# Will this change to a Trainium2 kernel pass its check?

The kernel runs 3 model parts in a row (gemma1b, dsv2, olmo1) on the 8 cores of one Trainium2 chip. It is written with Tile and Bass and kept as a source tree under src/, which a build step joins into one file. The check builds it, runs it in the instruction-level simulator with the race detector on, and compares the outputs with a reference. The source before the change passes.

## The change

~~~diff
--- a/src/common/exchange.py
+++ b/src/common/exchange.py
@@ -2,7 +2,7 @@
 from concourse.libnrt import get_dma_mask_from_physical, logical_to_physical_core_id, PhysicalAddress
 CHIP = [list(range(8))]
 class Round:
-    OPEN = 3
+    OPEN = 5
     def __init__(self, tc, into):
         self.tc, self.into, self.open = tc, into, []
     def __enter__(self):
--- a/src/dsv2/attn_out.py
+++ b/src/dsv2/attn_out.py
@@ -7,9 +7,9 @@
     a, z = (FIRST, OWN) if second else (0, FIRST)
     t = z - a
     parts, n = ((m.sums0, m.sums1), SPLIT) if second else ((m.sumsx,), TILES)
-    sq, out, root = (m.sqb, m.h2b, m.rsb) if second else (m.sqa, m.h2a, m.rsa)
-    banks, total = ((b[7], b[5]), b[6]) if second else ((b[0],), b[1])
-    uses = [*parts, m.x1, sq, root, out, m.y0a, c.ident, c.ones, c.gain, c.eps, total, *banks] + [m.hall2a, m.ha] * second
+    sq, outs, root = (m.sqb, (m.h2b0, m.h2b1), m.rsb) if second else (m.sqa, (m.h2a,), m.rsa)
+    banks, total = ((b[2], b[4]), b[5]) if second else ((b[0],), b[1])
+    uses = [*parts, m.x1, sq, root, *outs, m.y0a, c.ident, c.ones, c.gain, c.eps, total, *banks] + [m.hall2a, m.ha] * second
     with lanes.section("dsv2.attn_out", uses) as s:
         pe, act, dve = s.pe, s.act, s.dve
         s.warm()
@@ -28,8 +28,7 @@
             squared.append(act.up(norms.squares(nc, sq[:, tiles, :], m.x1[:, tiles, a:z])))
             nc.vector.wait_ge(dve.sem, x1)
             gains = norms.over_tokens(gain(c, "dsv2_g_m")[:, tiles], t)
-            sent = dve.up(nc.vector.tensor_tensor(out[:, tiles, :], m.x1[:, tiles, a:z], gains, ALU.mult))
-        s.free(dve, sent, out)
+            s.free(dve, dve.up(nc.vector.tensor_tensor(outs[i][:], m.x1[:, tiles, a:z], gains, ALU.mult)), outs[i])
         if second:
             s.free(dve, ffn_pack(nc, s, m), m.ha)
         for k in range(TILES):
--- a/src/dsv2/ffn.py
+++ b/src/dsv2/ffn.py
@@ -59,10 +59,9 @@
 def pack(nc, s, m):
     return s.dve.up(nc.vector.tensor_copy(m.ha[:].rearrange("p n (c t) -> p c n t", c=8), m.hall2a[:]))
 def pack_more(env, m):
-    for half, out in enumerate((m.hb0, m.hb1)):
-        with env.lanes.section("dsv2.pack_more", [m.hall2b, out]) as s:
-            tiles = slice(SPLIT * half, SPLIT * half + SPLIT)
-            s.dve.up(env.nc.vector.tensor_copy(out[:].rearrange("p n (c t) -> p c n t", c=8), m.hall2b[:, :, tiles, :]))
+    for arrived, out in ((m.hall2b0, m.hb0), (m.hall2b1, m.hb1)):
+        with env.lanes.section("dsv2.pack_more", [arrived, out]) as s:
+            s.dve.up(env.nc.vector.tensor_copy(out[:].rearrange("p n (c t) -> p c n t", c=8), arrived[:]))
 def lift_piece(env, m, first, last, split=0):
     nc, banks = env.nc, env.banks[:6] if split else env.banks[5 : 5 + min(3, last - first)]
     with env.lanes.section("dsv2.lift", [m.hb0, m.hb1, m.gate0, m.gate1, m.up0, m.up1, m.rootsb, m.act, m.hidb, *banks]) as s:
--- a/src/dsv2/plan.py
+++ b/src/dsv2/plan.py
@@ -46,13 +46,15 @@
     "sums1": (A + 27712, [128, 8, 8, 26], BF16),
     "x1": (A + 32480, [128, 16, 32], F32),
     "h2a": (A + 16352, [128, 16, 6], BF16),
-    "h2b": (A + 16544, [128, 16, 26], BF16),
+    "h2b0": (A + 16544, [128, 8, 26], BF16),
+    "h2b1": (A + 16960, [128, 8, 26], BF16),
     "rsa": (A + 13280, [128, 6], F32),
     "rsb": (A + 13312, [128, 26], F32),
     "rootsa": (CONST + 6112, [128, 8, 6], F32),
     "rootsb": (CONST + 2592, [128, 8, 26], F32),
     "hall2a": (A + 3328, [128, 8, 16, 6], BF16),
-    "hall2b": (A + 4864, [128, 8, 16, 26], BF16),
+    "hall2b0": (A + 4864, [128, 8, 8, 26], BF16),
+    "hall2b1": (A + 8192, [128, 8, 8, 26], BF16),
     "ha": (A + 17504, [128, 16, 48], BF16),
     "hb0": (A + 37088, [128, 8, 208], BF16),
     "hb1": (A + 40416, [128, 8, 208], BF16),
--- a/src/gemma1b/plan.py
+++ b/src/gemma1b/plan.py
@@ -65,7 +65,7 @@
     "partb": (A, [128, 8, 9, 16], BF16),
     "sumsa0": (A + 20544, [128, 8, 5, 32], BF16),
     "sumsa1": (A + 23104, [128, 8, 4, 32], BF16),
-    "sumsb": (A + 49792, [128, 8, 9, 16], BF16),
+    "sumsb": (W + 140800, [128, 8, 9, 16], BF16),
     "fold": (A + 11520, [128, 9, 32], F32),
     "fsq": (A + 12672, [128, 9, 32], BF16),
     "nat": (A + 20736, [128, 1152], BF16),
--- a/src/schedule.py
+++ b/src/schedule.py
@@ -112,7 +112,6 @@
         stream.gate()
         stream.batch(lifts[0])
         g_ffn.lift_waiting(env, g, 0, 1, 2)
-        warm.section(env, env.banks[7], 4)
         g_fold.start(env, g, 0)
         g_fold.start(env, g, 1)
         g_fold.finish(env, g, False, d.y0a)
@@ -140,7 +139,8 @@
     d_scores.run(env, d, g_ffn.lower_waiting(env, g))
 def dsv2_out(env, d, g, o):
     stream = env.stream
-    with Round(env.tc, [d.sumsx[:], d.sums0[:], d.sums1[:], d.hall2a[:], d.hall2b[:], g.sumsb[:], d.rootsa[:], d.rootsb[:]]) as r:
+    into = [d.sumsx[:], d.sums0[:], d.sums1[:], d.hall2a[:], d.hall2b0[:], d.hall2b1[:], d.rootsa[:], d.rootsb[:], g.sumsb[:]]
+    with Round(env.tc, into) as r:
         d_mix.start(env, d)
         r.scatter(0, d.partx[:])
         d_mix.products(env, d, 0)
@@ -150,12 +150,13 @@
         d_attn_out.run(env, d, False)
         r.gather(3, d.h2a[:])
         r.gather(6, d.rsa[:], "R p t -> S p R t")
+        d_attn_out.run(env, d, True)
+        r.gather(4, d.h2b0[:])
+        r.gather(5, d.h2b1[:])
+        r.gather(7, d.rsb[:], "R p t -> S p R t")
+        stream.sent(env.lanes)
         g_ffn.leave_lower(env, g)
-        r.scatter(5, g.partb[:])
-        d_attn_out.run(env, d, True)
-        r.gather(4, d.h2b[:])
-        r.gather(7, d.rsb[:], "R p t -> S p R t")
-        stream.sent(env.lanes)
+        r.scatter(8, g.partb[:])
         env.nc.scalar.preload_act_table_set(SILU)
         d_ffn.lift(env, d)
 def dsv2_ffn(env, d, g, o):
@@ -164,16 +165,10 @@
     stream.batch(*d_layer.lower_loads(env, d))
     more = o_layer.loads(env, o)
     stream.run((more["k"][:2], more["k"][2:]))
-    env.nc.scalar.preload_act_table_set(LOG_EXP)
-    warm.section(env, env.banks[7], 6)
-    g_fold.start(env, g)
     d_ffn.pack_more(env, d)
-    g_fold.finish(env, g, True, env.c.y0t)
-    env.nc.scalar.preload_act_table_set(SILU)
-    warm.section(env, env.banks[6], 4)
     d_ffn.lift_piece(env, d, 0, 3, split=SPLIT)
     d_ffn.lower(env, d)
-    g_output.rows(env, g)
+    g_fold.start(env, g)
 def settle(env, *last):
     env.nc.sync.clobber_nop([env.nc.sync.lower_ap(t[:]) for t in last])
 def tail(env, g, d, o, outs):
@@ -186,8 +181,6 @@
         env.stream.gate()
         more = o_layer.loads(env, o)
         env.stream.run((more["qkv"][:1], more["qkv"][1:]))
-        g_output.own(env, g, y0)
-        r.to_rank0(6, g.nat[:48, :], g_output.place(y0))
         d_ffn.lift_piece(env, d, 3, 6)
         nc.scalar.preload_act_table_set(LOG_EXP)
         d_fold.first(env, d)
@@ -199,9 +192,13 @@
         env.stream.gate()
         env.stream.run((more["v"][:2], more["v"][2:], more["wo"]))
         r.scatter(5, d.y1t[:, :, 0:6].rearrange("p (s n) t -> p s n t", s=8))
+        g_fold.finish(env, g, True, env.c.y0t)
         o_scores.prepare(env, o)
         for chunk in range(4):
             o_cache.run(env, o, chunk)
+        g_output.rows(env, g)
+        g_output.own(env, g, y0)
+        r.to_rank0(6, g.nat[:48, :], g_output.place(y0))
         d_ffn.lower_piece(env, d, 0, 4)
         o_token.run(env, o)
         d_ffn.lower_piece(env, d, 4, 9)
@@ -219,10 +216,10 @@
         r.to_rank0(7, d.nat0[:32, :], g_output.place(y1[0]))
         on_rank0(tc, lambda: d_output.store(env, y1, 0, outs[1]))
         d_fold.second(env, d, 1)
+        o_output.project(env, o)
+        r.to_rank0(9, o.y[:48, :], o_output.place(o.rows))
         d_output.rows(env, d, 1, outs[1], g_output.place)
         r.to_rank0(8, d.nat1[:32, :], g_output.place(y1[1]))
-        o_output.project(env, o)
-        r.to_rank0(9, o.y[:48, :], o_output.place(o.rows))
         o_output.store_own(env, o, outs[2])
         settle(env, d.sumsa, d.down, o.hall, o.mix, d.nat0, d.sumsb0, d.sumsb1, o.pt, o.p, o.new, o.st, o.s, o.hp, o.t, o.inv, o.vt, o.qr, o.prod,
                d.hidb, d.partb0, d.partb1, o.k0, o.k1, o.k2, o.k3, o.v0, o.v1, o.v2, o.v3, o.wq, o.wk, o.wv, *env.banks[:6])
~~~

## Review

The diff moves sumsb, splits hall2b and h2b, raises OPEN to 5 and reorders schedule.py. The start is the schedule around its hunks: in which order do the sections and exchanges of dsv2_out, dsv2_ffn and tail stand before the change?

~~~text
$ cat -n src/schedule.py | sed -n '134,213p'
134	        d_queries.squares(env, d)
135	        d_queries.products(env, d)
136	        d_queries.turn(env, d)
137	        d_keys.rotary(env, d)
138	        d_keys.run(env, d)
139	    env.nc.gpsimd.tensor_copy(env.c.y0t[:, :, :OWN], d.y0a[:])
140	    d_scores.run(env, d, g_ffn.lower_waiting(env, g))
141	def dsv2_out(env, d, g, o):
142	    stream = env.stream
143	    with Round(env.tc, [d.sumsx[:], d.sums0[:], d.sums1[:], d.hall2a[:], d.hall2b[:], g.sumsb[:], d.rootsa[:], d.rootsb[:]]) as r:
144	        d_mix.start(env, d)
145	        r.scatter(0, d.partx[:])
146	        d_mix.products(env, d, 0)
147	        r.scatter(1, d.part0[:])
148	        d_mix.products(env, d, 1)
149	        r.scatter(2, d.part1[:])
150	        d_attn_out.run(env, d, False)
151	        r.gather(3, d.h2a[:])
152	        r.gather(6, d.rsa[:], "R p t -> S p R t")
153	        g_ffn.leave_lower(env, g)
154	        r.scatter(5, g.partb[:])
155	        d_attn_out.run(env, d, True)
156	        r.gather(4, d.h2b[:])
157	        r.gather(7, d.rsb[:], "R p t -> S p R t")
158	        stream.sent(env.lanes)
159	        env.nc.scalar.preload_act_table_set(SILU)
160	        d_ffn.lift(env, d)
161	def dsv2_ffn(env, d, g, o):
162	    stream = env.stream
163	    stream.gate()
164	    stream.batch(*d_layer.lower_loads(env, d))
165	    more = o_layer.loads(env, o)
166	    stream.run((more["k"][:2], more["k"][2:]))
167	    env.nc.scalar.preload_act_table_set(LOG_EXP)
168	    warm.section(env, env.banks[7], 6)
169	    g_fold.start(env, g)
170	    d_ffn.pack_more(env, d)
171	    g_fold.finish(env, g, True, env.c.y0t)
172	    env.nc.scalar.preload_act_table_set(SILU)
173	    warm.section(env, env.banks[6], 4)
174	    d_ffn.lift_piece(env, d, 0, 3, split=SPLIT)
175	    d_ffn.lower(env, d)
176	    g_output.rows(env, g)
177	def settle(env, *last):
178	    env.nc.sync.clobber_nop([env.nc.sync.lower_ap(t[:]) for t in last])
179	def tail(env, g, d, o, outs):
180	    nc, tc = env.nc, env.tc
181	    y0, y1 = g_output.buffer(env), d_output.buffers(env)
182	    into = [d.sumsa[:], o.hall[:], o.mixall[:], d.sumsb0[:], d.sumsb1[:], o.res[:], y0[:], y1[0][:], y1[1][:], o.rows[:], o.roots[:]]
183	    with Round(tc, into) as r:
184	        r.scatter(0, d.parta[:])
185	        env.stream.sent(env.lanes)
186	        env.stream.gate()
187	        more = o_layer.loads(env, o)
188	        env.stream.run((more["qkv"][:1], more["qkv"][1:]))
189	        g_output.own(env, g, y0)
190	        r.to_rank0(6, g.nat[:48, :], g_output.place(y0))
191	        d_ffn.lift_piece(env, d, 3, 6)
192	        nc.scalar.preload_act_table_set(LOG_EXP)
193	        d_fold.first(env, d)
194	        o_entry.start(env, o, d.y1t)
195	        r.gather(1, o.h[:])
196	        o_entry.finish(env, o)
197	        r.gather(10, o.rs[:], "R p t -> S p R t")
198	        env.stream.sent(env.lanes)
199	        env.stream.gate()
200	        env.stream.run((more["v"][:2], more["v"][2:], more["wo"]))
201	        r.scatter(5, d.y1t[:, :, 0:6].rearrange("p (s n) t -> p s n t", s=8))
202	        o_scores.prepare(env, o)
203	        for chunk in range(4):
204	            o_cache.run(env, o, chunk)
205	        d_ffn.lower_piece(env, d, 0, 4)
206	        o_token.run(env, o)
207	        d_ffn.lower_piece(env, d, 4, 9)
208	        r.scatter(3, d.partb0[:])
209	        d_ffn.lower_piece(env, d, 9, 14, o_scores.products(env, o, each=4))
210	        o_scores.weights(env, o)
211	        d_ffn.lower_piece(env, d, 14, 16)
212	        r.scatter(4, d.partb1[:])
213	        o_scores.flip(env, o)
~~~

The schedule shows one Round for dsv2_out, with the olmo1 loads and the start of g_fold after it. The diff changes Round.OPEN from 3 to 5. How does Round count semaphores and close its open exchanges?

~~~text
$ cat -n src/common/exchange.py | sed -n '1,80p'
1	from concourse import mybir
2	from concourse.libnrt import get_dma_mask_from_physical, logical_to_physical_core_id, PhysicalAddress
3	CHIP = [list(range(8))]
4	class Round:
5	    OPEN = 3
6	    def __init__(self, tc, into):
7	        self.tc, self.into, self.open = tc, into, []
8	    def __enter__(self):
9	        self.ctx = self.tc.collective(replica_groups=CHIP, shared_outs=self.into, sems=2 * len(self.into))
10	        self.cc = self.ctx.__enter__()
11	        return self
12	    def __exit__(self, *exc):
13	        if exc[0] is None:
14	            self._end(0)
15	        return self.ctx.__exit__(*exc)
16	    def _end(self, but):
17	        while len(self.open) > but:
18	            sem, mine = self.open.pop(0)
19	            self.cc.wait_inc(sem, self.tc.nc.gpsimd.remote_dma_broadcast_local_sem_inc, acquire_for_writing=[mine], block_collective=True)
20	    def _send(self, i, mine, **how):
21	        self._end(self.OPEN)
22	        ended = self.cc.sems[len(self.into) + i]
23	        count = self.cc.remote_dma_broadcast_einops(self.into[i], mine, remote_sem=self.cc.sems[i], local_sem=ended, **how)
24	        self.open.append((ended, mine))
25	        self.cc.wait_inc(self.cc.sems[i], count, acquire=[self.into[i]])
26	    def gather(self, i, mine, pattern="R p n t -> S p R n t"):
27	        self._send(i, mine, repeat=pattern)
28	    def scatter(self, i, mine, pattern="R p S n t -> S p R n t"):
29	        self._send(i, mine, rearrange=pattern)
30	    def last_send(self):
31	        return self.cc.last_trigger
32	    def to_rank0(self, i, mine, place):
33	        tc, cc, every = self.tc, self.cc, self.into[i]
34	        for arm in tc.SwitchCoreId(engines=[mybir.EngineType.Pool], n=128):
35	            rank = arm.logical % 8
36	            if rank:
37	                pid, rid, mask = _route(arm, 0)
38	                cc.remote_dma(place(rank), mine, remote_sem=cc.sems[i], pid=pid, routing_id=rid, dma_engine_mask=mask)
39	            else:
40	                phys = [logical_to_physical_core_id(arm.logical + r, arm.node_id_4) for r in range(8)]
41	                total = sum(get_dma_mask_from_physical(p, phys[0]).bit_count() for p in phys[1:])
42	                cc.wait_inc(cc.sems[i], total, acquire=[every])
43	def _route(arm, rank):
44	    phys = logical_to_physical_core_id(arm.logical - arm.logical % 8 + rank, arm.node_id_4)
45	    to = PhysicalAddress.from_phys(phys, node_id=arm.node_id_4)
46	    return to.pnc, to.rid, get_dma_mask_from_physical(int(arm) % 128, phys)
47	def on_rank0(tc, body):
48	    for arm in tc.SwitchCoreId(engines=[mybir.EngineType.SP], n=128):
49	        if arm.logical % 8 == 0:
50	            body()
~~~

The schedule does not show offsets. The diff puts g.sumsb at W + 140800, so the placement of gemma1b matters. Which gemma1b tiles are based on W and A, and which bytes does each take?

~~~text
$ cat -n src/gemma1b/plan.py | sed -n '1,80p'
1	from src.common.arena import BF16, CONST, F32, WEIGHT as W, WORK as A
2	TABLE = {
3	    "wk0": (W, [128, 4, 256], BF16),
4	    "wk1": (W + 2048, [128, 5, 256], BF16),
5	    "wv": (W + 4608, [128, 9, 256], BF16),
6	    "wq": (W + 9216, [128, 9, 256], BF16),
7	    "wo": (W + 13824, [128, 2, 1152], BF16),
8	    "gate": (W + 22080, [128, 9, 864], BF16),
9	    "up0": (W + 37632, [128, 4, 864], BF16),
10	    "up1": (W + 44544, [128, 5, 864], BF16),
11	    "down": (W + 53184, [128, 7, 1152], BF16),
12	    "xo": (A, [128, 1152], BF16),
13	    "xt": (A + 2304, [128, 9, 48], F32),
14	    "sq": (A + 4032, [128, 9, 48], BF16),
15	    "xg": (A + 4896, [128, 9, 48], F32),
16	    "rs": (A + 49600, [128, 48], F32),
17	    "kprod": (A + 6624, [128, 4, 48], F32),
18	    "ksq": (A + 7392, [128, 2, 48], BF16),
19	    "krs": (A + 7584, [128, 48], F32),
20	    "kvo": (A + 7776, [128, 4, 48], BF16),
21	    "kvall": (A + 8160, [128, 8, 4, 48], BF16),
22	    "xgo": (A + 11232, [128, 9, 48], BF16),
23	    "xq": (W + 69312, [128, 2, 1152], BF16),
24	    "sqq": (W + 73920, [128, 9, 192], BF16),
25	    "xgq": (A + 20544, [128, 9, 192], BF16),
26	    "vt": (A + 47008, [128, 2, 384], BF16),
27	    "v": (A + 43168, [128, 3, 256], BF16),
28	    "qprod": (A + 15168, [128, 4, 192], F32),
29	    "qsq": (A + 18240, [128, 2, 192], BF16),
30	    "rq": (A + 19008, [128, 2], F32),
31	    "rs2": (A + 19072, [128, 48], F32),
32	    "pause": (W + 79744, [128, 1024], BF16),
33	    "qt": (A + 19776, [128, 2, 192], BF16),
34	    "sm": (A + 20544, [128, 2, 384], F32),
35	    "p": (A + 23616, [128, 2, 384], BF16),
36	    "qraw": (A + 25920, [128, 2, 192], F32),
37	    "kraw": (A + 27456, [128, 2, 48], F32),
38	    "pt": (A + 28224, [128, 3, 192], BF16),
39	    "st": (A + 29376, [128, 16], F32),
40	    "mix": (A + 29440, [128, 2, 192], BF16),
41	    "yhead0": (A + 15168, [128, 8, 5, 24], BF16),
42	    "yhead1": (A + 17088, [128, 8, 4, 24], BF16),
43	    "ysums0": (A + 49792, [128, 8, 5, 24], BF16),
44	    "ysums1": (A + 51712, [128, 8, 4, 24], BF16),
45	    "t": (A + 30208, [128, 9, 48], F32),
46	    "h2": (A + 31936, [128, 9, 32], BF16),
47	    "h2c": (A + 32512, [128, 9, 16], BF16),
48	    "x1": (A + 45280, [128, 9, 32], F32),
49	    "x1b": (CONST + 1920, [128, 9, 16], F32),
50	    "hall": (A + 32800, [128, 8, 9, 32], BF16),
51	    "hallc": (A + 37408, [128, 8, 9, 16], BF16),
52	    "roots": (A + 13280, [128, 8, 32], F32),
53	    "rootsc": (A + 14304, [128, 8, 16], F32),
54	    "eps2": (CONST + 2496, [128, 48], BF16),
55	    "root": (A + 14816, [128, 32], F32),
56	    "rootc": (A + 14944, [128, 16], F32),
57	    "xtg": (A + 20544, [128, 9, 48], F32),
58	    "ygg": (A + 22272, [128, 9, 48], F32),
59	    "gg": (A + 24000, [128, 9], F32),
60	    "act": (A, [128, 3, 256], F32),
61	    "hida": (A + 3072, [128, 7, 256], BF16),
62	    "hidb": (A + 52096, [128, 7, 128], BF16),
63	    "parta0": (A + 6912, [128, 8, 5, 32], BF16),
64	    "parta1": (A + 9472, [128, 8, 4, 32], BF16),
65	    "partb": (A, [128, 8, 9, 16], BF16),
66	    "sumsa0": (A + 20544, [128, 8, 5, 32], BF16),
67	    "sumsa1": (A + 23104, [128, 8, 4, 32], BF16),
68	    "sumsb": (A + 49792, [128, 8, 9, 16], BF16),
69	    "fold": (A + 11520, [128, 9, 32], F32),
70	    "fsq": (A + 12672, [128, 9, 32], BF16),
71	    "nat": (A + 20736, [128, 1152], BF16),
72	}
~~~

Gemma1b's plan gives sumsb 8*9*16*2 = 2304 bytes, so W + 140800 to W + 143104, and fold begins at A + 11520, fsq at A + 12672, nat at A + 20736. The exchange file counts per-exchange semaphores and leaves sources open. Which dsv2 tiles share these bytes?

~~~text
$ cat -n src/dsv2/plan.py | sed -n '1,80p'
1	from src.common.arena import BF16, CONST, F32, WEIGHT as W, WORK as A
2	TABLE = {
3	    "wkv": (W + 69312, [128, 16, 576], BF16),
4	    "wq": (W + 87744, [128, 16, 384], BF16),
5	    "wqr": (W + 100032, [128, 9, 128], BF16),
6	    "lift": (W + 104128, [128, 4, 512], BF16),
7	    "wo": (W + 108224, [128, 2, 2048], BF16),
8	    "gate0": (W + 116480, [128, 5568], BF16),
9	    "gate1": (W + 127616, [128, 5568], BF16),
10	    "up0": (W, [128, 5568], BF16),
11	    "up1": (W + 11136, [128, 5568], BF16),
12	    "down": (W + 22272, [128, 6, 2048], BF16),
13	    "wtmp": (A + 39712, [128, 2, 384], F32),
14	    "y0a": (CONST + 5536, [128, 9, 32], BF16),
15	    "yall": (W + 138752, [128, 8, 9, 32], BF16),
16	    "sqall": (W + 143360, [128, 9, 256], BF16),
17	    "rsq": (A + 53952, [128, 2], F32),
18	    "yg": (A + 25152, [128, 16, 32], BF16),
19	    "sq": (A + 15328, [128, 9, 32], BF16),
20	    "sqa": (A + 15328, [128, 16, 6], BF16),
21	    "sqb": (A + 15520, [128, 16, 26], BF16),
22	    "lv": (A + 13280, [128, 4, 256], BF16),
23	    "rs": (A + 17376, [128, 32], F32),
24	    "lat": (A + 17504, [128, 5, 32], BF16),
25	    "latg": (A + 17824, [128, 4, 32], F32),
26	    "lsq": (A + 18336, [128, 4, 32], BF16),
27	    "lrs": (A + 18592, [128, 32], F32),
28	    "mixa": (A + 18720, [128, 2, 48], BF16),
29	    "mixb": (A + 18912, [128, 2, 208], BF16),
30	    "latall": (A + 29920, [128, 8, 5, 32], BF16),
31	    "q": (A + 32480, [128, 3, 256], BF16),
32	    "kn": (A + 34016, [128, 2, 256], BF16),
33	    "kr": (A + 16352, [128, 2, 256], BF16),
34	    "v": (A + 36064, [128, 2, 256], BF16),
35	    "t": (A + 47008, [128, 2, 256], F32),
36	    "kt": (A + 20736, [128, 2, 256], F32),
37	    "sm": (W + 146944, [128, 4, 256], F32),
38	    "st": (A + 53888, [128, 16], F32),
39	    "p": (W + 138752, [128, 4, 256], BF16),
40	    "pt": (W + 144896, [128, 2, 2, 256], BF16),
41	    "partx": (A + 37088, [128, 8, 16, 6], BF16),
42	    "part0": (A + 38624, [128, 8, 8, 26], BF16),
43	    "part1": (A + 41952, [128, 8, 8, 26], BF16),
44	    "sumsx": (A + 22848, [128, 8, 16, 6], BF16),
45	    "sums0": (A + 24384, [128, 8, 8, 26], BF16),
46	    "sums1": (A + 27712, [128, 8, 8, 26], BF16),
47	    "x1": (A + 32480, [128, 16, 32], F32),
48	    "h2a": (A + 16352, [128, 16, 6], BF16),
49	    "h2b": (A + 16544, [128, 16, 26], BF16),
50	    "rsa": (A + 13280, [128, 6], F32),
51	    "rsb": (A + 13312, [128, 26], F32),
52	    "rootsa": (CONST + 6112, [128, 8, 6], F32),
53	    "rootsb": (CONST + 2592, [128, 8, 26], F32),
54	    "hall2a": (A + 3328, [128, 8, 16, 6], BF16),
55	    "hall2b": (A + 4864, [128, 8, 16, 26], BF16),
56	    "ha": (A + 17504, [128, 16, 48], BF16),
57	    "hb0": (A + 37088, [128, 8, 208], BF16),
58	    "hb1": (A + 40416, [128, 8, 208], BF16),
59	    "act": (A + 34560, [128, 3, 208], F32),
60	    "hida": (A + 19744, [128, 6, 48], BF16),
61	    "hidb": (A, [128, 6, 208], BF16),
62	    "parta": (A + 23232, [128, 8, 16, 6], BF16),
63	    "sumsa": (A + 24768, [128, 8, 16, 6], BF16),
64	    "partb0": (A + 37920, [128, 8, 8, 26], BF16),
65	    "partb1": (A + 41248, [128, 8, 8, 26], BF16),
66	    "sumsb0": (A + 44576, [128, 8, 8, 26], BF16),
67	    "sumsb1": (A + 47904, [128, 8, 8, 26], BF16),
68	    "y1t": (A + 51232, [128, 16, 32], BF16),
69	    "nat0": (A + 23232, [128, 1024], BF16),
70	    "nat1": (A + 20736, [128, 1024], BF16),
71	}
~~~

The change moves g_fold.start to the end of dsv2_ffn and g_fold.finish behind the olmo1 loads of tail. The offsets of those loads are needed. Where does each tile of olmo1 lie relative to W + 140800 and A + 11520?

~~~text
$ grep -rnE . src/olmo1/plan.py
1:from src.common.arena import BF16, CONST, F32, WEIGHT as W, WORK as A
2:TABLE = {
3:    **{f"k{i}": (W + 71424 + 6144 * i, [128, 24, 128], BF16) for i in range(4)},
4:    **{f"v{i}": (W + 46848 + 6144 * i, [128, 24, 128], BF16) for i in range(4)},
5:    "wq": (W + 96000, [128, 16, 256], BF16),
6:    "wk": (W + 104192, [128, 16, 256], BF16),
7:    "wv": (W + 138752, [128, 16, 256], BF16),
8:    "wo0": (W + 112384, [128, 8, 256], BF16),
9:    "wo1": (W + 146944, [128, 8, 256], BF16),
10:    "mean": (A + 3264, [128, 6], F32),
11:    "cen": (A + 2496, [128, 16, 6], F32),
12:    "sq": (A + 20320, [128, 16, 6], BF16),
13:    "rs": (A + 20704, [128, 6], F32),
14:    "roots": (CONST + 6304, [128, 8, 6], F32),
15:    "h": (A + 20512, [128, 16, 6], BF16),
16:    "hall": (A + 13280, [128, 8, 16, 6], BF16),
17:    "hp": (A + 17504, [128, 16, 48], BF16),
18:    "qk": (A + 14816, [128, 192], BF16),
19:    "turned": (A + 15200, [128, 192], F32),
20:    "qr": (A + 15968, [128, 192], BF16),
21:    "vt": (A + 16352, [128, 96], F32),
22:    "prod": (A + 16736, [128, 96], F32),
23:    "s": (A + 17120, [128, 96], F32),
24:    "st": (A + 17504, [128, 16], F32),
25:    "p": (A + 17568, [128, 128], BF16),
26:    "inv": (A + 17824, [128, 96], F32),
27:    "ps": (A + 11520, [128, 128], BF16),
28:    "pt": (A + 11776, [128, 2, 96], BF16),
29:    "new": (A + 18528, [128, 128], F32),
30:    "t": (A + 19040, [128, 96], F32),
31:    "mix": (A + 19424, [128, 2, 48], BF16),
32:    "mixall": (A + 52256, [128, 8, 2, 48], BF16),
33:    "res": (A + 30400, [128, 8, 2, 6], BF16),
34:    "yt": (A + 30592, [128, 96], BF16),
35:    "rows": (A + 7424, [128, 1792], BF16),
36:    "y": (A + 31296, [128, 256], BF16),
37:}
~~~

The olmo1 plan puts wv at W + 138752 with 16*256*2 = 8192 bytes, up to W + 146944, so it covers sumsb at W + 140800 to W + 143104. g_fold is the section started late. Which tiles do its start and finish read and write, and on which banks?

~~~text
$ cat -n src/gemma1b/fold.py | sed -n '1,60p'
1	from src.common import ffn, norms
2	from src.common.consts import ALU, gain
3	from src.gemma1b.config import FIRST, OWN, SPLIT, TILES
4	PARTS = ((0, SPLIT), (SPLIT, TILES))
5	def _view(m, second):
6	    a, z = (FIRST, OWN) if second else (0, FIRST)
7	    return z - a, m.fsq[:, :, : z - a], m.fold[:, :, : z - a]
8	def start(env, m, part=None):
9	    nc, c, second = env.nc, env.c, part is None
10	    t, sq, yg = _view(m, second)
11	    (a, z), sums, bank = ((0, TILES), m.sumsb, env.banks[7]) if second else (PARTS[part], (m.sumsa0, m.sumsa1)[part], env.banks[7 - part])
12	    with env.lanes.section("gemma.fold", [sums, m.fold, m.fsq, c.ident, c.gain, bank]) as s:
13	        s.warm()
14	        full = ffn.fold(nc, s.pe, c.ident, bank[:, : (z - a) * t], lambda r: sums[:, r, :, :])
15	        y = bank[:, : (z - a) * t].rearrange("p (n t) -> p n t", n=z - a)
16	        nc.scalar.wait_ge(s.pe.sem, full)
17	        got = s.act.up(norms.squares(nc, sq[:, a:z, :], y))
18	        s.free(s.act, got, m.fsq)
19	        nc.vector.wait_ge(s.act.sem, got)
20	        s.dve.up(nc.vector.tensor_tensor(yg[:, a:z, :], y, norms.over_tokens(gain(c, "gemma1b_g_m2")[:, a:z], t), ALU.mult))
21	def finish(env, m, second, out):
22	    nc, c, bank = env.nc, env.c, env.banks[6 if second else 5]
23	    t, sq, yg = _view(m, second)
24	    x1 = m.x1b if second else m.x1
25	    eps2 = m.eps2[:, FIRST:] if second else m.eps2[:, :FIRST]
26	    with env.lanes.section("gemma.folded", [m.fold, m.fsq, m.rs2, m.eps2, x1, out, c.ident, c.ones, bank]) as s:
27	        s.warm()
28	        nc.tensor.matmul(bank[:, :t], c.ident[:, :], eps2, start=True, stop=False)
29	        for k in range(TILES):
30	            last = nc.tensor.matmul(bank[:, :t], c.ones[:, :], sq[:, k, :], start=False, stop=k == TILES - 1)
31	        root = norms.root(nc, s, m.rs2[:, :t], bank[:, :t], 0.0, (s.pe, s.pe.up(last)))
32	        nc.vector.wait_ge(s.act.sem, root)
33	        scaled = s.dve.up(nc.vector.tensor_tensor(yg, yg, norms.over_tiles(m.rs2[:, :t], TILES), ALU.mult))
34	        nc.vector.wait_ge(s.dve.sem, scaled)
35	        dst = out[:, :, FIRST:] if out is c.y0t else out[:]
36	        s.free(s.dve, s.dve.up(nc.vector.tensor_tensor(dst, yg, x1[:], ALU.add)), out)
37	        s.tick(s.dve)
~~~

The overlap of sumsb with olmo1 wv depends on when the wv load is issued; dsv2_ffn and tail both call o_layer.loads. Which key of loads carries wv?

~~~text
$ cat -n src/olmo1/layer.py | sed -n '1,50p'
1	from src.olmo1.config import CHUNK
2	def loads(env, m):
3	    rows = lambda name: env.ins["olmo1_" + name].rearrange("(k p) n -> p k n", p=128)
4	    cache = lambda name: env.ins["olmo1_" + name].rearrange("b h (s j) e -> (h s) b (j e)", j=2)
5	    wide = lambda t: t[:].rearrange("p (b x) e -> p b (x e)", x=2)
6	    chunks = lambda cached, tensors: [(t, cached[:, CHUNK // 2 * i : CHUNK // 2 * (i + 1), :], wide(t)) for i, t in enumerate(tensors)]
7	    wo = rows("w_o")
8	    return {
9	        "k": chunks(cache("k_past"), (m.k0, m.k1, m.k2, m.k3)),
10	        "qkv": [(m.wq, rows("w_q")), (m.wk, rows("w_k")), (m.wv, rows("w_v"))],
11	        "v": chunks(cache("v_past"), (m.v0, m.v1, m.v2, m.v3)),
12	        "wo": [(m.wo0, wo[:, 0:8, :]), (m.wo1, wo[:, 8:16, :])],
13	    }
~~~

The schedule orders the streams by gate, batch, run and sent. Where are stream and sumsb used in the tree?

~~~text
$ grep -rnE 'def (gate|batch|run|sent|section|free|warm|loads|lower_loads|place|tile|__getattr__|__enter__|__exit__|preload|up|gates)\b|sumsb\b|hall2b|h2b|WEIGHT|WORK =|class |stream\.(gate|batch|run|sent)|loads\(' src
src/olmo1/mix.py:4:def run(env, m):
src/olmo1/output.py:20:def place(every):
src/olmo1/layer.py:2:def loads(env, m):
src/olmo1/plan.py:1:from src.common.arena import BF16, CONST, F32, WEIGHT as W, WORK as A
src/olmo1/cache.py:4:def run(env, m, chunk):
src/olmo1/token.py:4:def run(env, m):
src/gemma1b/mix.py:3:def run(env, m):
src/gemma1b/queries.py:4:def run(env, m):
src/gemma1b/output.py:11:def place(every):
src/gemma1b/layer.py:4:def attention_loads(env, m):
src/gemma1b/layer.py:8:def lift_loads(env, m):
src/gemma1b/layer.py:11:def lower_loads(env, m):
src/gemma1b/plan.py:1:from src.common.arena import BF16, CONST, F32, WEIGHT as W, WORK as A
src/gemma1b/plan.py:68:    "sumsb": (A + 49792, [128, 8, 9, 16], BF16),
src/gemma1b/fold.py:11:    (a, z), sums, bank = ((0, TILES), m.sumsb, env.banks[7]) if second else (PARTS[part], (m.sumsa0, m.sumsa1)[part], env.banks[7 - part])
src/gemma1b/scores.py:4:def run(env, m):
src/gemma1b/attn_out.py:4:def run(env, m):
src/gemma1b/keys.py:5:def run(env, m, t):
src/schedule.py:36:def run(tc, ins, outs, stack):
src/schedule.py:52:    wk0, wk1, wq, wv, wo = g_layer.attention_loads(env, g)
src/schedule.py:57:        stream.batch(*loads, queue=nc.scalar)
src/schedule.py:59:    stream.run(([rows[0]], setup.own_angles(env.ins, t, pid), [wv], [rows[1]], [wq], setup.query_angles(env.ins, env.c, t, pid)))
src/schedule.py:67:        stream.sent(env.lanes)
src/schedule.py:68:        stream.gate()
src/schedule.py:69:        lifts = g_layer.lift_loads(env, g)
src/schedule.py:70:        stream.run(([wo], [lifts[0]], [lifts[1]]))
src/schedule.py:80:        stream.sent(env.lanes)
src/schedule.py:81:        stream.gate()
src/schedule.py:82:        stream.batch(lifts[2])
src/schedule.py:86:        stream.sent(env.lanes, [g.pause])
src/schedule.py:93:    stream.gate()
src/schedule.py:94:    more = d_layer.attention_loads(env, d)
src/schedule.py:95:    stream.run((g_layer.lower_loads(env, g), [more["w_q"]], [more["w_kv"]], [more["w_lift"]], more["w_o"]))
src/schedule.py:107:    lifts = d_layer.lift_loads(env, d)
src/schedule.py:111:        stream.sent(env.lanes)
src/schedule.py:112:        stream.gate()
src/schedule.py:113:        stream.batch(lifts[0])
src/schedule.py:124:        stream.sent(env.lanes)
src/schedule.py:125:        stream.gate()
src/schedule.py:126:        stream.run([load] for load in lifts[1:3])
(99 lines in all)
~~~

The printed loads put wv under qkv, and schedule line 188 runs qkv after g_fold.start reads sumsb. The grep left stream undefined. The second attn_out now precedes leave_lower. Which banks do lower_waiting and leave_lower hold, and when is partb filled?

~~~text
$ cat -n src/gemma1b/ffn.py | sed -n '1,80p'
1	from src.common import ffn
2	from src.common.consts import ACT
3	from src.gemma1b.config import FIRST, HIDDEN_TILES, LATE, OWN, SPLIT, TILES
4	TILES_ROWS = [(i, rows) for i, (_, rows) in enumerate(HIDDEN_TILES)]
5	AT = [at for at, _ in HIDDEN_TILES]
6	ROWS = [rows for _, rows in HIDDEN_TILES]
7	MORE = 8 * (OWN - FIRST)
8	WAIT = {0: (0, 1), 1: (2, 3), 2: (4, 5), 4: (6,)}
9	LOWER_WAIT = (6, 7)
10	def _weights(m):
11	    gate = lambda i, k: m.gate[:, k, AT[i] : AT[i] + ROWS[i]]
12	    return gate, lambda i, k: m.up0[:, k, AT[i] : AT[i] + ROWS[i]] if k < LATE else m.up1[:, k - LATE, AT[i] : AT[i] + ROWS[i]]
13	def _lift(nc, s, m, banks, tiles, hid, moving, columns, root):
14	    return ffn.lift(
15	        nc, s, banks, tiles, TILES, *_weights(m), moving,
16	        ACT.Gelu_apprx_tanh, lambda i: m.act[:, i, :], lambda i: hid[: ROWS[i], i, :], columns, root=root,
17	    )
18	def _down(m):
19	    return lambda n, k: m.down[: ROWS[k], k, 128 * n : 128 * n + 128]
20	def _lower(nc, s, m, banks, outs, hid, out, ready, columns, halves=None, between=None):
21	    ffn.lower(
22	        nc, s, banks, outs, len(ROWS), _down(m),
23	        lambda k: hid[: ROWS[k], k, :], ready,
24	        out, columns, lambda bank: bank.rearrange("p (c t) -> p c t", c=8), halves, between,
25	    )
26	def first(env, m, more, late):
27	    nc, b = env.nc, env.banks
28	    uses = [m.hall, m.roots, m.gate, m.up0, m.up1, m.down, m.act, m.hida, m.parta0, m.parta1, *b[:7]]
29	    uses += {id(t): t for t in more}.values()
30	    with env.lanes.section("gemma.ffn", uses) as s:
31	        s.warm()
32	        ready = _lift(nc, s, m, b[0:3], TILES_ROWS, m.hida, lambda k: m.hall[:, :, k, :], 8 * FIRST, m.roots[:])
33	        out = ffn.in_halves(SPLIT, m.parta0, m.parta1)
34	        _lower(nc, s, m, b[3:7], range(TILES), m.hida, out, ready, 8 * FIRST, (SPLIT, m.parta0, m.parta1), lambda i: late(s, i))
35	def lift_waiting(env, m, *tiles):
36	    place = {i: (env.banks[b], 2 * MORE * j) for b, group in WAIT.items() for j, i in enumerate(group)}
37	    banks = {id(place[i][0]): place[i][0] for i in tiles}.values()
38	    with env.lanes.section("gemma.lift", [m.hallc, m.gate, m.up0, m.up1, *banks]) as s:
39	        ffn.lift_waiting(env.nc, s, tiles, TILES, *_weights(m), lambda k: m.hallc[:, :, k, :], place.get, MORE)
40	def leave_waiting(env, m):
41	    groups = [(env.banks[b], tiles, ROWS[tiles[-1]]) for b, tiles in WAIT.items()]
42	    with env.lanes.section("gemma.leave", [m.act, m.hidb, m.rootsc, *(bank for bank, _, _ in groups)]) as s:
43	        ffn.leave_waiting(env.nc, s, groups, MORE, ACT.Gelu_apprx_tanh, m.act, lambda tiles: m.hidb[:, tiles[0] : tiles[-1] + 1, :], m.rootsc[:])
44	def lower_waiting(env, m):
45	    banks = [env.banks[i] for i in LOWER_WAIT]
46	    work = lambda s: ffn.lower_waiting(env.nc, s, range(len(banks) * 4), len(ROWS), _down(m), lambda k: m.hidb[: ROWS[k], k, :], lambda n: (banks[n // 4], MORE * (n % 4)), MORE)
47	    return (m.hidb, m.down, *banks), work
48	def leave_lower(env, m):
49	    nc, banks = env.nc, [env.banks[i] for i in LOWER_WAIT]
50	    first = 4 * len(banks)
51	    with env.lanes.section("gemma.leave", [m.hidb, m.down, m.partb, *banks, env.banks[3]]) as s:
52	        wide = lambda bank, n: bank[:, : MORE * n].rearrange("p (n c t) -> p c n t", n=n, c=8)
53	        s.act.up(nc.scalar.copy(m.partb[:, :, 0:4, :], wide(banks[0], 4)))
54	        s.dve.up(nc.vector.tensor_copy(m.partb[:, :, 4:8, :], wide(banks[1], 4)))
55	        last = ffn.lower_waiting(nc, s, range(first, TILES), len(ROWS), _down(m), lambda k: m.hidb[: ROWS[k], k, :], lambda n: (env.banks[3], MORE * (n - first)), MORE)
56	        nc.scalar.wait_ge(s.pe.sem, last)
57	        s.act.up(nc.scalar.copy(m.partb[:, :, first:, :], wide(env.banks[3], TILES - first)))
~~~

Stream and lanes are still not seen. The common folder should hold them. What do gate, batch and sent do in the sources of common?

~~~text
$ grep -rnE . src/common/stream.py
1:class Stream:
2:    DEPTH = 8
3:    TURN = 24000
4:    def __init__(self, tc):
5:        self.tc, self.turn = tc, 0
6:        self.sems = [tc.alloc_semaphore(f"stream{i}") for i in range(self.DEPTH)]
7:        self.left, self.ticks, self.need = tc.alloc_semaphore("left"), 0, 0
8:    def sent(self, lanes, pause=(), arrived=()):
9:        pool = self.tc.nc.gpsimd
10:        if arrived:
11:            pool.keepalive_nop([pool.lower_ap(t[:]) for t in arrived])
12:        with lanes.section("sent", list(pause[:1])) as s:
13:            s.pool.up(self.tc.nc.gpsimd.nop())
14:            for t in pause:
15:                self.tc.nc.gpsimd.wait_ge(s.pool.sem, s.pool.n)
16:                s.pool.up(self.tc.nc.gpsimd.memset(t[:], 0.0))
17:            self.tc.nc.gpsimd.nop().then_inc(self.left, 1)
18:        self.ticks += 1
19:    def gate(self):
20:        self.need = self.ticks
21:    def batch(self, *loads, queue=None):
22:        queue = queue or self.tc.nc.sync
23:        sem = self.sems[self.turn % self.DEPTH]
24:        loads = [piece for load in loads for piece in self._cut(*load)]
25:        tensors = list({id(load[0]): load[0] for load in loads}.values())
26:        with self.tc.tile_critical(name=f"load{self.turn}", done={(sem, 16 * len(loads)): [t[:] for t in tensors]}):
27:            if self.need:
28:                queue.wait_ge(self.left, self.need)
29:                self.need = 0
30:            for tensor, source, *dst in loads:
31:                queue.dma_start(dst[0] if dst else tensor[:], source).then_inc(sem, 16)
32:        self.turn += 1
33:    def _cut(self, tensor, source, *dst):
34:        into = dst[0] if dst else tensor[:]
35:        if len(into.shape) < 3:
36:            return [(tensor, source, into)]
37:        rows, row = into.shape[1], 2 * into.shape[0] // 16
38:        for n in into.shape[2:]:
39:            row *= n
40:        step = max(1, self.TURN // row)
(48 lines in all)
~~~

Banks 6 and 7 stay filled from lower_waiting until leave_lower, and the moved attn_out uses 2, 4, 5 now. OPEN = 5 still applies to tail, where parta and o.h stay open longer. Which sends and writes follow in tail, and does one reach an open source?

~~~text
$ cat -n src/schedule.py | sed -n '200,245p'
200	        env.stream.run((more["v"][:2], more["v"][2:], more["wo"]))
201	        r.scatter(5, d.y1t[:, :, 0:6].rearrange("p (s n) t -> p s n t", s=8))
202	        o_scores.prepare(env, o)
203	        for chunk in range(4):
204	            o_cache.run(env, o, chunk)
205	        d_ffn.lower_piece(env, d, 0, 4)
206	        o_token.run(env, o)
207	        d_ffn.lower_piece(env, d, 4, 9)
208	        r.scatter(3, d.partb0[:])
209	        d_ffn.lower_piece(env, d, 9, 14, o_scores.products(env, o, each=4))
210	        o_scores.weights(env, o)
211	        d_ffn.lower_piece(env, d, 14, 16)
212	        r.scatter(4, d.partb1[:])
213	        o_scores.flip(env, o)
214	        o_mix.run(env, o)
215	        r.gather(2, o.mix[:])
216	        on_rank0(tc, lambda: g_output.store(env, y0, outs[0], after=r.last_send()))
217	        d_fold.second(env, d, 0)
218	        d_output.rows(env, d, 0, outs[1], g_output.place)
219	        r.to_rank0(7, d.nat0[:32, :], g_output.place(y1[0]))
220	        on_rank0(tc, lambda: d_output.store(env, y1, 0, outs[1]))
221	        d_fold.second(env, d, 1)
222	        d_output.rows(env, d, 1, outs[1], g_output.place)
223	        r.to_rank0(8, d.nat1[:32, :], g_output.place(y1[1]))
224	        o_output.project(env, o)
225	        r.to_rank0(9, o.y[:48, :], o_output.place(o.rows))
226	        o_output.store_own(env, o, outs[2])
227	        settle(env, d.sumsa, d.down, o.hall, o.mix, d.nat0, d.sumsb0, d.sumsb1, o.pt, o.p, o.new, o.st, o.s, o.hp, o.t, o.inv, o.vt, o.qr, o.prod,
228	               d.hidb, d.partb0, d.partb1, o.k0, o.k1, o.k2, o.k3, o.v0, o.v1, o.v2, o.v3, o.wq, o.wk, o.wv, *env.banks[:6])
229	        on_rank0(tc, lambda: (d_output.store(env, y1, 1, outs[1]), o_output.store(env, o, outs[2])))
230	        settle(env, d.nat1, d.y1t, o.y, o.yt, o.mixall, o.res, o.wo0, o.wo1, *env.banks[6:])
~~~

Gather 2 on line 215: OPEN = 5 ends parta there, ahead of rows into nat0 on line 218. Line 190 sends g.nat, A + 20736, with no entry in Round.open, and d.nat1 at the same address is written later. How does the library track the source of remote_dma?

~~~text
$ grep -rnE '(def (remote_dma|remote_dma_broadcast_einops|wait_inc|collective|_remote)\b|local_sem|acquire_for_writing|local.*complet|source.*(read|overwrit|reus)|release.*(local|source))' lib/concourse/tile.py
(library or docs, not printed)
~~~

The library answers it: the text at lib/concourse/tile.py 1122 says that for remote_dma Tile picks the completion semaphore that frees the source, unless local_sem is given, and Round.to_rank0 gives none, so g.nat is likely free before d.nat1 is written. Hardware banks inside dsv2 sections and the act tables were not read and stay open. What does the check return?

## Verdict

1. sumsb moves to W+140800 through W+143104, inside olmo1 wv (W+138752 through W+146944). olmo1/layer.py 10 puts wv in qkv, issued at schedule.py 188. fold.py 12-20 reads sumsb in start, now at the end of dsv2_ffn and before that load; finish reads fold and fsq, not sumsb. dsv2 p ends at W+140800. yall covers these bytes; its readers likely precede the Round.
2. fold and fsq (A+11520 through A+13248) now live until finish. hall2b1 ends at A+11520, olmo1 hall starts at A+13280, and ps and pt at A+11520 and A+11776 are likely written after finish.
3. Banks 6 and 7 stay filled until leave_lower; the earlier attn_out takes 2, 4 and 5, and leave_lower takes 3, 6 and 7. No clash.
4. OPEN = 5: in tail, parta ends at gather 2 (line 215), before nat0 at the same bytes (line 218). o.h and o.rs stay open to the exit, and no tile in the three printed plans written after them covers A+20512 through A+20728. partb ends at the exit of its Round, likely before d.hidb at A is written.
5. g.nat shares A+20736 with d.nat1; to_rank0 gives remote_dma no local_sem, so Tile picks the semaphore that frees the source.
6. The weightiest risk is wv over sumsb; program order plus likely Tile tracking closes it. Still open, weighed as small: the entry guard for yall, the scalar table used by squares in start, and the banks of the remaining sections.

Forecast: passes.

## The check

~~~text
tile_stack_gemma1b_dsv2_olmo1.py: 49 modules, 2097 lines
Relative error of output 0 in the simulator: 5.162e-03
Relative error of output 1 in the simulator: 6.758e-03
Relative error of output 2 in the simulator: 7.625e-03
1 passed
~~~

## What the pass rests on

The check passed, which does not show why. The reading put the greatest weight on g_fold.start reading sumsb before the wv load takes the same bytes. How does the arena place tiles, and what in it tells Tile that sumsb and wv overlap?

~~~text
$ grep -rnE . src/common/arena.py
1:from types import SimpleNamespace
2:from concourse import mybir
3:BF16, F32 = mybir.dt.bfloat16, mybir.dt.float32
4:CONST, WORK, WEIGHT, END = 0, 7616, 61696, 212800
5:class Arena:
6:    def __init__(self, nc, stack):
7:        self.nc = nc
8:        self.base = -(-nc.sbuf_base // 64) * 64
9:        self.slab = stack.enter_context(nc.sbuf_tensor("arena", [128, END // 4], F32, align_bytes=64))
10:        assert nc.sbuf_base - self.base >= END, (nc.sbuf_base, self.base)
11:        self.banks = [stack.enter_context(nc.psum_tensor(f"bank{i}", [128, 512], F32)) for i in range(8)]
12:    def lay(self, prefix, table):
13:        out = {}
14:        for name, (at, shape, dtype) in table.items():
15:            size = 2 if dtype == BF16 else 4
16:            for n in shape[1:]:
17:                size *= n
18:            assert at % 32 == 0 and at + size <= END, (prefix, name, at, size)
19:            out[name] = self.nc.alloc_sbuf_tensor_at(f"{prefix}_{name}", shape, dtype, offset=self.base + at)
20:        return SimpleNamespace(**out)
21:def half(bank):
22:    return bank[:, :].bitcast(BF16)
~~~

The first printed copy of schedule.py was the old text. The exact lines of the changed dsv2_ffn and tail are needed for a patch. In which order do g_fold.start, the qkv load and g_fold.finish stand there now?

~~~text
$ cat -n src/schedule.py | sed -n '139,205p'
139	    d_scores.run(env, d, g_ffn.lower_waiting(env, g))
140	def dsv2_out(env, d, g, o):
141	    stream = env.stream
142	    into = [d.sumsx[:], d.sums0[:], d.sums1[:], d.hall2a[:], d.hall2b0[:], d.hall2b1[:], d.rootsa[:], d.rootsb[:], g.sumsb[:]]
143	    with Round(env.tc, into) as r:
144	        d_mix.start(env, d)
145	        r.scatter(0, d.partx[:])
146	        d_mix.products(env, d, 0)
147	        r.scatter(1, d.part0[:])
148	        d_mix.products(env, d, 1)
149	        r.scatter(2, d.part1[:])
150	        d_attn_out.run(env, d, False)
151	        r.gather(3, d.h2a[:])
152	        r.gather(6, d.rsa[:], "R p t -> S p R t")
153	        d_attn_out.run(env, d, True)
154	        r.gather(4, d.h2b0[:])
155	        r.gather(5, d.h2b1[:])
156	        r.gather(7, d.rsb[:], "R p t -> S p R t")
157	        stream.sent(env.lanes)
158	        g_ffn.leave_lower(env, g)
159	        r.scatter(8, g.partb[:])
160	        env.nc.scalar.preload_act_table_set(SILU)
161	        d_ffn.lift(env, d)
162	def dsv2_ffn(env, d, g, o):
163	    stream = env.stream
164	    stream.gate()
165	    stream.batch(*d_layer.lower_loads(env, d))
166	    more = o_layer.loads(env, o)
167	    stream.run((more["k"][:2], more["k"][2:]))
168	    d_ffn.pack_more(env, d)
169	    d_ffn.lift_piece(env, d, 0, 3, split=SPLIT)
170	    d_ffn.lower(env, d)
171	    g_fold.start(env, g)
172	def settle(env, *last):
173	    env.nc.sync.clobber_nop([env.nc.sync.lower_ap(t[:]) for t in last])
174	def tail(env, g, d, o, outs):
175	    nc, tc = env.nc, env.tc
176	    y0, y1 = g_output.buffer(env), d_output.buffers(env)
177	    into = [d.sumsa[:], o.hall[:], o.mixall[:], d.sumsb0[:], d.sumsb1[:], o.res[:], y0[:], y1[0][:], y1[1][:], o.rows[:], o.roots[:]]
178	    with Round(tc, into) as r:
179	        r.scatter(0, d.parta[:])
180	        env.stream.sent(env.lanes)
181	        env.stream.gate()
182	        more = o_layer.loads(env, o)
183	        env.stream.run((more["qkv"][:1], more["qkv"][1:]))
184	        d_ffn.lift_piece(env, d, 3, 6)
185	        nc.scalar.preload_act_table_set(LOG_EXP)
186	        d_fold.first(env, d)
187	        o_entry.start(env, o, d.y1t)
188	        r.gather(1, o.h[:])
189	        o_entry.finish(env, o)
190	        r.gather(10, o.rs[:], "R p t -> S p R t")
191	        env.stream.sent(env.lanes)
192	        env.stream.gate()
193	        env.stream.run((more["v"][:2], more["v"][2:], more["wo"]))
194	        r.scatter(5, d.y1t[:, :, 0:6].rearrange("p (s n) t -> p s n t", s=8))
195	        g_fold.finish(env, g, True, env.c.y0t)
196	        o_scores.prepare(env, o)
197	        for chunk in range(4):
198	            o_cache.run(env, o, chunk)
199	        g_output.rows(env, g)
200	        g_output.own(env, g, y0)
201	        r.to_rank0(6, g.nat[:48, :], g_output.place(y0))
202	        d_ffn.lower_piece(env, d, 0, 4)
203	        o_token.run(env, o)
204	        d_ffn.lower_piece(env, d, 4, 9)
205	        r.scatter(3, d.partb0[:])
~~~

The arena gives every name a fixed address and the printed lines put no slot between sumsb and wv, so emission order is what separates them. In the changed file line 171 starts the fold and line 183 issues qkv. Does the check fail at the fold's read when that order is turned round?

The safety rests on g_fold.start (schedule.py 171) standing ahead of the qkv load (183). It guards sumsb at W+140800 through W+143104, which lies inside olmo1 wv, W+138752 through W+146944. With start placed after the load, Tile should order the fold's matmul reads of sumsb after the DMA into wv. The reads then find bytes last written through olmo1 wv, and the simulator's check on reads should refuse them. No order is missing, so no race is expected.

~~~diff
--- a/src/schedule.py
+++ b/src/schedule.py
@@ -168,7 +168,6 @@
     d_ffn.pack_more(env, d)
     d_ffn.lift_piece(env, d, 0, 3, split=SPLIT)
     d_ffn.lower(env, d)
-    g_fold.start(env, g)
 def settle(env, *last):
     env.nc.sync.clobber_nop([env.nc.sync.lower_ap(t[:]) for t in last])
 def tail(env, g, d, o, outs):
@@ -181,6 +180,7 @@
         env.stream.gate()
         more = o_layer.loads(env, o)
         env.stream.run((more["qkv"][:1], more["qkv"][1:]))
+        g_fold.start(env, g)
         d_ffn.lift_piece(env, d, 3, 6)
         nc.scalar.preload_act_table_set(LOG_EXP)
         d_fold.first(env, d)
~~~

Bad read: the build should succeed and the simulator should stop at the PE matmul in gemma.fold that reads sumsb, with a message that its bytes are uninitialized or potentially conflicting with olmo1 wv.

~~~text
tile_stack_gemma1b_dsv2_olmo1.py: 49 modules, 2097 lines
E   concourse.bass_interp.WorkerFailure: Worker process crashed during simulation: 1 (exit code 1), 2 (exit code 1), 3 (exit code 1), 4 (exit code 1), 5 (exit code 1), 6 (exit code 1), 7 (exit code 1), 8 (exit code 1)
E   Worker 1 raised RuntimeError: Attempt to read data for sbuf tensor timed_kernel/gemma_sumsb_176 (id: 89) accessed memory that's potentially conflicting with
E     - timed_kernel/olmo_wv_260 (debug: Some(OpDebugInfo(OpDebugInfoData { op_name: None, tensorizer_id: None, filename: Some("tile_stack_gemma1b_dsv2_olmo1.py"), lineno: Some(22), bass_funcname: Some("common_arena__Arena.lay"), kernel_name: Some("test_tile_stack_gemma1b_dsv2_olmo1:timed_kernel"), 
E    [len(self.mem_ids) = 215]
E   caused by RuntimeError: in instruction I-2715: OpDebugInfo(OpDebugInfoData { op_name: None, tensorizer_id: None, filename: Some("tile_stack_gemma1b_dsv2_olmo1.py"), lineno: Some(87), bass_funcname: Some("common_order__Engine.__getattr__.<locals>.call"), kernel_name: Some("test_tile_stack_gemma1b_dsv2_olmo1:timed_kernel"), 
E   (The other workers' errors are in this exception's `raised`, and on stderr.)
1 failed
~~~

## Why

The change puts gemma1b sumsb at W+140800 through W+143104, inside olmo1 wv, W+138752 through W+146944. It passes with g_fold.start at the end of dsv2_ffn in src/schedule.py, ahead of the tail's qkv load, which carries wv; g_fold.finish does not read sumsb. The try moved only g_fold.start behind that load, and the read of sumsb was refused as potentially conflicting with olmo_wv; the printed lines name no race. The runs do not isolate the other parts: OPEN = 5, the new banks, the split tiles and the later finish. To carry away: the source before the change and the version that passed both emit the fold's read of sumsb ahead of the wv load, and the version that failed had sumsb inside wv with that read emitted after the load.

Read before the verdict: src/schedule.py:134-213, src/common/exchange.py:1-80, src/gemma1b/plan.py:1-80, src/dsv2/plan.py:1-80, src/gemma1b/fold.py:1-60, src/olmo1/layer.py:1-50, src/gemma1b/ffn.py:1-80, src/schedule.py:200-245.
